# Will this change to a Trainium2 kernel pass its check?

The kernel runs 3 model parts in a row (cnx2, whispe, mpt1b) on the 8 cores of one Trainium2 chip. It is written with Tile and Bass and kept as a source tree under src/, which a build step joins into one file. The check builds it, runs it in the instruction-level simulator with the race detector on, and compares the outputs with a reference. The source before the change passes.

## The change

~~~diff
--- a/src/cnx2/down.py
+++ b/src/cnx2/down.py
@@ -1,8 +1,10 @@
 from src.cnx2.config import CHUNKS
 from src.common.partials import tile_sums
-def down(g, s, c, ready=None):
+def down(g, s, c, ready=None, only=None):
     t, pe = g.t, g.lanes.pe
     for n, tile in enumerate(CHUNKS[c]):
+        if only is not None and n != only:
+            continue
         half, at = tile // 3, tile % 3 * 128
         hid = t["hid1" + "ab"[half]]
         if ready:
--- a/src/mpt1b/cache.py
+++ b/src/mpt1b/cache.py
@@ -1,11 +1,12 @@
 from src.common.consts import BF
 from src.mpt1b.config import PER
-def flip(g, s, c):
+def flip(g, s, c, ring="flip", dve_too=True):
     t, L, nc = g.t, g.lanes, g.nc
     pe, act, dve, pool = L.all
     K, KT, n = t[f"K{c}"], t[f"KT{c}"], PER // 2
-    for half, (lane, copy) in enumerate(((dve, nc.vector.tensor_copy), (act, nc.scalar.copy))):
-        at, bank = g.rings["flip"].take(pe)
+    for half in range(2):
+        lane, copy = (dve, nc.vector.tensor_copy) if dve_too and half == 0 else (act, nc.scalar.copy)
+        at, bank = g.rings[ring].take(pe)
         ps = bank[:].bitcast(BF)
         blocks = ps.rearrange("p (b h q s) -> p b q h s", h=2, q=2, s=64)
         for i in range(2 * n):
@@ -14,6 +15,6 @@
         s.done(m, K, t["ident"], bank)
         lane.wait(m)
         m = lane.mark(copy(KT[:, half * n:half * n + n, :, :, :].rearrange("p b h q s -> p (b h q s)"), ps))
-        g.rings["flip"].give(at, m)
+        g.rings[ring].give(at, m)
         s.done(m, KT, bank)
 
--- a/src/schedule.py
+++ b/src/schedule.py
@@ -19,7 +19,7 @@
 from src.whispe.qkv import qkv
 def run(g):
     b = g.banks
-    g.rings = {"flip": Ring(*b[3:7]), "down1": Ring(*b[0:6]), "down2": Ring(*(b[i] for i in (2, 4, 5, 7, 0, 3, 6)))}
+    g.rings = {"flip": Ring(*b[3:7]), "late": Ring(b[3], b[7], b[0], b[4]), "down1": Ring(*b[0:6]), "down2": Ring(*(b[i] for i in (2, 4, 5, 7, 0, 3, 6)))}
     begin(g)
     layer_1(g)
     enter_whispe(g)
@@ -74,7 +74,7 @@
             down1.down(g, s, c, ready)
         down1.send(g, c)
     with L.section("cnx2.owned") as s:
-        down1.down(g, s, 3)
+        down1.down(g, s, 3, only=0)
         m = merge(g, s, False, b[6])
         m, _ = pair_norm(g, s, "_2", b[6][:], t["z2"], b[6], config2.EPS, [m], keep=t["y0"])
         to_whispe = t["z2"], pair_blocks, (b[7], b[0]), [((t["hs2a"], t["hs2b"]), t["cols2"], config2.COL_GA, config2.COL_BA)], ([m], [m])
@@ -87,10 +87,11 @@
         g.ex.gather(t["h2" + c][:], t["hs2" + c][:], "R p k c -> S p k R c", alone=(c == "b"))
     for h in range(2):
         g.ex.gather(t["yA"][:, h, :], t["y0"][64 * h:64 * h + 16, :], "R i c -> S (R i) c")
+    with L.section("whispe.gap") as s:
+        down1.down(g, s, 3, only=1)
+        for c in range(2, 6):
+            flip(g, s, c)
     down1.send(g, 3)
-    with L.section("whispe.gap") as s:
-        for c in range(2, 8):
-            flip(g, s, c)
     st.issue("load.o2", g.wo2[1:], after=[t["h2b"]])
     a = g.attention = Attention(g)
     with L.section("whispe.first") as s:
@@ -157,6 +158,9 @@
         to_channels(g, s, *to_mlp, chunks=(1,))
     for c in "ab":
         g.ex.gather(t["hm" + c][:], t["hsB" + c][:], "R p k c -> S p R k c")
+    with L.section("mpt1b.gap") as s:
+        for c in range(6, 8):
+            flip(g, s, c, ring="late", dve_too=False)
     st.issue("load.V2", g.V[2:] + load3.out_weights(g), after=[t["hmb"]])
 def next_token(g):
     t, b, L = g.t, g.banks, g.lanes
~~~

## Review

The diff moves the flips of c = 6 and 7 into a new mpt1b.gap section with a new ring named late, and splits down1.down for chunk 3 by the argument only. This look at src/schedule.py, which the diff changes, asks what runs between those places.

~~~text
$ cat -n src/schedule.py | sed -n '18,97p'
18	from src.whispe.oproj import oproj
19	from src.whispe.qkv import qkv
20	def run(g):
21	    b = g.banks
22	    g.rings = {"flip": Ring(*b[3:7]), "down1": Ring(*b[0:6]), "down2": Ring(*(b[i] for i in (2, 4, 5, 7, 0, 3, 6)))}
23	    begin(g)
24	    layer_1(g)
25	    enter_whispe(g)
26	    first_rows(g)
27	    own_rows(g)
28	    next_token(g)
29	    end(g)
30	def begin(g):
31	    nc, t, st = g.nc, g.t, g.stream
32	    st.issue("load.window", load1.window(g))
33	    st.issue("load.vectors1", load1.vectors(g), queue=nc.scalar)
34	    consts.identities(nc, t)
35	    with g.lanes.section("begin.warm") as s:
36	        warm(g, s, 3, g.banks[5], t["brows"], by="ones")
37	    st.issue("load.up1", load1.up_weights(g))
38	    g.K, g.V = load3.cache(g, "K"), load3.cache(g, "V")
39	    g.wo2, g.mlp2, g.w3 = load2.out_weights(g), load2.mlp(g), load3.weights(g)
40	    st.issue("load.down1", load1.down_weights(g) + load2.vectors(g) + load2.bias_rows(g) + load3.vectors(g))
41	def layer_1(g):
42	    t, b, st, L = g.t, g.banks, g.stream, g.lanes
43	    with L.section("cnx2.rows") as s:
44	        act_table(g, ACT.Gelu_apprx_tanh)
45	        m = norm1.norm(g, s, conv(g, s))
46	        norm1.channels(g, s, 0, m)
47	    with L.section("cnx2.rows2") as s:
48	        norm1.channels(g, s, 1, m)
49	    for c in range(2):
50	        norm1.send(g, c)
51	    with L.section("cnx2.gap") as s:
52	        warm(g, s, 14, b[7], t["wup1a"])
53	        fold(g, s)
54	        columns(g, s, t["rows2"], config2.N_COLS, b[0], t["cols2"])
55	    st.issue("load.K0", g.K[:5] + load1.residual(g, "xr1") + load2.qkv_weights(g), after=[t["h1b"]])
56	    consts.selections(g.nc, t)
57	    qkv3.slope_bias(g)
58	    with L.section("cnx2.up") as s:
59	        mix3.clear_weights(g, s)
60	        grn.sizes(g, s, up(g, s))
61	    grn.send(g)
62	    with L.section("cnx2.gap2") as s:
63	        flip(g, s, 0)
64	        flip(g, s, 1)
65	        columns(g, s, t["rows3"], 16, b[1], t["cols3"])
66	        warm(g, s, 4, b[7], t["wup1a"])
67	    st.issue("load.K5", g.K[5:] + g.wo2[:1], after=[t["allp1"]])
68	    for c in range(3):
69	        with L.section(f"cnx2.down{c}") as s:
70	            ready = None
71	            if c == 0:
72	                ready = grn.scale(g, s)
73	                act_table(g, ACT.Exp)
74	            down1.down(g, s, c, ready)
75	        down1.send(g, c)
76	    with L.section("cnx2.owned") as s:
77	        down1.down(g, s, 3)
78	        m = merge(g, s, False, b[6])
79	        m, _ = pair_norm(g, s, "_2", b[6][:], t["z2"], b[6], config2.EPS, [m], keep=t["y0"])
80	        to_whispe = t["z2"], pair_blocks, (b[7], b[0]), [((t["hs2a"], t["hs2b"]), t["cols2"], config2.COL_GA, config2.COL_BA)], ([m], [m])
81	        to_channels(g, s, *to_whispe, chunks=(0,))
82	    with L.section("cnx2.owned2") as s:
83	        to_channels(g, s, *to_whispe, chunks=(1,))
84	def enter_whispe(g):
85	    t, b, st, L = g.t, g.banks, g.stream, g.lanes
86	    for c in "ab":
87	        g.ex.gather(t["h2" + c][:], t["hs2" + c][:], "R p k c -> S p k R c", alone=(c == "b"))
88	    for h in range(2):
89	        g.ex.gather(t["yA"][:, h, :], t["y0"][64 * h:64 * h + 16, :], "R i c -> S (R i) c")
90	    down1.send(g, 3)
91	    with L.section("whispe.gap") as s:
92	        for c in range(2, 8):
93	            flip(g, s, c)
94	    st.issue("load.o2", g.wo2[1:], after=[t["h2b"]])
95	    a = g.attention = Attention(g)
96	    with L.section("whispe.first") as s:
97	        m_q, m_k, m_v = qkv(g, s)
~~~

Those lines showed flips of c = 2 to 7 in one section at lines 91-93, down1.down for chunk 3 at line 77, and down1.send(g, 3) at line 90. Lines 95-174 of src/schedule.py are to show what surrounds the new mpt1b.gap section.

~~~text
$ cat -n src/schedule.py | sed -n '95,174p'
95	    a = g.attention = Attention(g)
96	    with L.section("whispe.first") as s:
97	        m_q, m_k, m_v = qkv(g, s)
98	        a.scores(s, 0, m_q, m_k)
99	        a.largest(s, 0)
100	        a.soft(s, 0)
101	        a.scores(s, 1)
102	        a.scores(s, 2, m_v)
103	        a.weigh(s, 0)
104	        a.largest(s, 1)
105	        a.value(s, 0, m_v)
106	        a.keep(s, 0)
107	    a.send_first()
108	    g.root.collect("y0", t["y0"], 4)
109	    st.issue("load.w3", g.mlp2[:1] + g.w3[:1] + g.mlp2[1:] + g.w3[1:] + load1.residual(g, "xr1B"), after=[t["rmixA"]])
110	def first_rows(g):
111	    t, b, st, L, a = g.t, g.banks, g.stream, g.lanes, g.attention
112	    with L.section("whispe.attend") as s:
113	        a.soft(s, 1)
114	        a.largest(s, 2)
115	        a.scores(s, 3)
116	        for q in range(1, 7):
117	            a.soft(s, q + 1)
118	            a.weigh(s, q)
119	            if q < 6:
120	                a.largest(s, q + 2)
121	            if q > 1:
122	                a.value(s, q - 1)
123	            if q < 5:
124	                a.scores(s, q + 3)
125	            if q > 2:
126	                a.keep(s, q - 2)
127	            if q == 4:
128	                m_o = oproj(g, s, True, b[0])
129	        m_z, m_k = pair_norm(g, s, "_A", b[0][:], t["zA"], b[0], config2.EPS, [m_o], keep=t["x2A"])
130	        act_table(g, ACT.Gelu_apprx_tanh)
131	        a.weigh(s, 7)
132	        a.value(s, 6)
133	        a.keep(s, 5)
134	        to_channels(g, s, t["zA"], pair_blocks, (b[0], b[2]), [((t["hAa"], t["hAb"]), t["cols2"], config2.COL_GM, config2.COL_BM)], ([m_z, *m_k], [m_z, a.marks["exp", 5]]))
135	        a.value(s, 7)
136	        a.keep(s, 6)
137	        a.keep(s, 7)
138	    a.send()
139	    with L.section("whispe.mlpA") as s:
140	        fold3(g, s, "q", True)
141	        mlp_first.up_down(g, s, b[0], b[2:4])
142	    mlp_first.send(g)
143	    st.issue("load.V0", g.V[:2], after=[t["rypAb"]])
144	def own_rows(g):
145	    t, b, st, L = g.t, g.banks, g.stream, g.lanes
146	    with L.section("whispe.owned") as s:
147	        fold3(g, s, "k", False)
148	        oproj(g, s, False, b[4])
149	        mlp_first.owned(g, s, b[0])
150	    mlp_first.send_owned(g)
151	    with L.section("whispe.normB") as s:
152	        m, _ = pair_norm(g, s, "_B", b[4][:], t["zB"], b[4], config2.EPS, keep=t["x2B"])
153	        merge(g, s, True, b[7])
154	        to_mlp = t["zB"], pair_blocks, (b[5], b[6]), [((t["hsBa"], t["hsBb"]), t["cols2"], config2.COL_GM, config2.COL_BM)], ([m], [m])
155	        to_channels(g, s, *to_mlp, chunks=(0,))
156	    with L.section("whispe.normB2") as s:
157	        to_channels(g, s, *to_mlp, chunks=(1,))
158	    for c in "ab":
159	        g.ex.gather(t["hm" + c][:], t["hsB" + c][:], "R p k c -> S p R k c")
160	    st.issue("load.V2", g.V[2:] + load3.out_weights(g), after=[t["hmb"]])
161	def next_token(g):
162	    t, b, L = g.t, g.banks, g.lanes
163	    with L.section("mpt1b.queries") as s:
164	        act_table(g, ACT.Exp)
165	        m = mlp_first.total(g, s)
166	        m, _ = pair_norm(g, s, "_3", t["y1A"][:], t["z3"], t["y1A"], config3.EPS, [m])
167	        m = qkv3.channels(g, s, b[1:3], [m])
168	        qkv3.queries(g, s, b[0], m)
169	    g.root.collect("y0B", t["y0B"], 4)
170	    with L.section("mpt1b.scores") as s:
171	        m_w = fold3(g, s, "v", False)
172	        m = scores(g, s, b[1], b[2])
173	        m = *m, qkv3.values(g, s, b[3], m_w)
174	        act_table(g, ACT.Gelu_apprx_tanh)
~~~

Those lines showed banks 4, 0, 7, 5 and 6 passed in own_rows at lines 148-154, ahead of the new section's place, and load.w3 and load.V0 issued earlier. This grep asks where class Ring, section, partials.tile_sums and the K and KT tiles named in the diff are set across src/.

~~~text
$ grep -rnE 'class |def (section|take|give|done|open|mark|wait|need|tile_sums|issue|send|gather)\b|KT|"K\{|f"K|"K[0-9]|rings\[|tile_sums|partials' src
src/mpt1b/mix.py:38:def send(g):
src/mpt1b/plan.py:4:    **{f"K{c}": ("ks", 4096 * c, [128, PER, 2, 128], BF) for c in range(CHUNKS)},
src/mpt1b/plan.py:6:    **{f"KT{c}": ("kt", 4096 * c, [128, PER, 2, 2, 64], BF) for c in range(CHUNKS)},
src/mpt1b/cache.py:6:    K, KT, n = t[f"K{c}"], t[f"KT{c}"], PER // 2
src/mpt1b/cache.py:8:        at, bank = g.rings["flip"].take(pe)
src/mpt1b/cache.py:16:        m = lane.mark(copy(KT[:, half * n:half * n + n, :, :, :].rearrange("p b h q s -> p (b h q s)"), ps))
src/mpt1b/cache.py:17:        g.rings["flip"].give(at, m)
src/mpt1b/cache.py:18:        s.done(m, KT, bank)
src/mpt1b/scores.py:8:    caches = [t[f"KT{c}"] for c in range(8)]
src/mpt1b/out.py:18:def send(g):
src/cnx2/down.py:2:from src.common.partials import tile_sums
src/cnx2/down.py:10:        m = tile_sums(g, s, lambda k: hid[:, k, at:at + 128], t["wdn1"], g.rings["down1"], (t[f"yp1{c}"], n))
src/cnx2/down.py:12:def send(g, c):
src/cnx2/norm.py:25:def send(g, chunk):
src/cnx2/grn.py:15:def send(g):
src/cnx2/merge.py:2:from src.common.partials import add_terms
src/common/partials.py:1:def tile_sums(g, s, lhs, w, ring, out):
src/common/arena.py:20:class Arena:
src/common/stream.py:1:class Stream:
src/common/stream.py:10:    def issue(self, name, loads, after=(), queue=None):
src/common/order.py:2:class Lane:
src/common/order.py:5:    def mark(self, inst):
src/common/order.py:9:    def wait(self, *marks):
src/common/order.py:16:class Ring:
src/common/order.py:19:    def take(self, lane):
src/common/order.py:24:    def give(self, at, *marks):
src/common/order.py:26:class Section:
src/common/order.py:29:    def done(self, mark, *tensors):
src/common/order.py:34:class Lanes:
src/common/order.py:42:    def section(self, name):
src/common/root.py:11:class Root:
src/common/root.py:33:    def gather(self, name, src):
src/common/exchange.py:2:class Exchange:
src/common/exchange.py:12:    def gather(self, dst, src, pattern, sizes=None, alone=False):
src/whispe/mlp.py:2:from src.common.partials import add_terms, tile_sums
src/whispe/mlp.py:19:        m = tile_sums(g, s, lambda k: t["hid2"][:, k, tile * 128:(tile + 1) * 128], t["wdn2"], g.rings["down2"], (t[f"yp2{c}"], n))
src/whispe/mlp.py:21:def send(g, c):
src/whispe/mlp_first.py:23:def send(g):
src/whispe/attend.py:5:class Attention:
src/whispe/attend.py:78:    def send(self):
(43 lines in all)
~~~

The grep gave src/common/order.py for Lane, Ring and Section, src/mpt1b/plan.py lines 4 and 6 for the K and KT tiles in regions ks and kt, and src/common/partials.py line 1 for tile_sums. This look at src/common/order.py asks what take, give, done and section order, and for which tensors.

~~~text
$ cat -n src/common/order.py | sed -n '1,75p'
1	from contextlib import contextmanager
2	class Lane:
3	    def __init__(self, tc, engine, name):
4	        self.engine, self.sem, self.n, self.base = engine, tc.alloc_semaphore(name), 0, 0
5	    def mark(self, inst):
6	        inst.then_inc(self.sem, 1)
7	        self.n += 1
8	        return self, self.n
9	    def wait(self, *marks):
10	        need = {}
11	        for lane, n in marks:
12	            need[lane] = max(n, need.get(lane, 0))
13	        for lane, n in need.items():
14	            if n > lane.base:
15	                self.engine.wait_ge(lane.sem, n - lane.base)
16	class Ring:
17	    def __init__(self, *slots):
18	        self.slots, self.credits, self.n = slots, [()] * len(slots), 0
19	    def take(self, lane):
20	        at = self.n % len(self.slots)
21	        self.n += 1
22	        lane.wait(*self.credits[at])
23	        return at, self.slots[at]
24	    def give(self, at, *marks):
25	        self.credits[at] = marks
26	class Section:
27	    def __init__(self):
28	        self.table, self.tail = {}, []
29	    def done(self, mark, *tensors):
30	        lane, n = mark
31	        self.table.setdefault((lane.sem, n - lane.base), []).extend(t[:] for t in tensors)
32	    def last(self, lane, *tensors):
33	        self.tail.append((lane, tensors))
34	class Lanes:
35	    def __init__(self, tc):
36	        nc = tc.nc
37	        self.tc = tc
38	        self.pe, self.act, self.dve, self.pool = (
39	            Lane(tc, e, n) for e, n in ((nc.tensor, "pe"), (nc.scalar, "act"), (nc.vector, "dve"), (nc.gpsimd, "pool")))
40	        self.all = (self.pe, self.act, self.dve, self.pool)
41	    @contextmanager
42	    def section(self, name):
43	        s = Section()
44	        with self.tc.tile_critical(name=name, done=s.table):
45	            yield s
46	            for lane, tensors in s.tail:
47	                s.done((lane, lane.n), *tensors)
48	            for lane in self.all:
49	                if lane.n > lane.base:
50	                    s.done((lane, lane.n))
51	        for lane in self.all:
52	            lane.base = lane.n
~~~

The same grep named src/common/arena.py line 20 and plan lines 4 and 6, regions ks and kt. This grep asks where ks, kt, hid1, wdn1 and yp1 are placed, so that sharers of their bytes can be seen.

~~~text
$ grep -rnE '"(ks|kt|hid1[ab]?|wdn1|yp1[^"]*|up|wup1a)"|f"yp1|PER\b.*=|^CHUNKS' src
src/mpt1b/mix.py:31:            m = nc.tensor.matmul(b_m[:, 2 * b:2 * b + 2], caches[b // PER][:, b % PER, q, :], pT[:, q, b, :], start=(q == 0), stop=(q == 1))
src/mpt1b/config.py:4:CHUNKS = 8
src/mpt1b/config.py:5:PER = 64 // CHUNKS
src/mpt1b/plan.py:4:    **{f"K{c}": ("ks", 4096 * c, [128, PER, 2, 128], BF) for c in range(CHUNKS)},
src/mpt1b/plan.py:5:    **{f"V{c}": ("ks", 4096 * c, [128, PER, 2, 128], BF) for c in range(CHUNKS)},
src/mpt1b/plan.py:6:    **{f"KT{c}": ("kt", 4096 * c, [128, PER, 2, 2, 64], BF) for c in range(CHUNKS)},
src/mpt1b/scores.py:12:            m = nc.tensor.matmul(b_s[:, c:c + 1], caches[b // PER][:, b % PER, h, :, :].rearrange("p q s -> p (q s)"), t["qT3"][:, c:c + 1], start=True, stop=True)
src/cnx2/down.py:7:        hid = t["hid1" + "ab"[half]]
src/cnx2/down.py:10:        m = tile_sums(g, s, lambda k: hid[:, k, at:at + 128], t["wdn1"], g.rings["down1"], (t[f"yp1{c}"], n))
src/cnx2/down.py:11:        s.done(m, hid, t["wdn1"])
src/cnx2/down.py:13:    g.ex.scatter(g.t[f"yr1{c}"][:], g.t[f"yp1{c}"][:], "R (S i) t c -> S (R i) t c", sizes={"i": 16})
src/cnx2/grn.py:31:    for hid in (t["hid1a"], t["hid1b"]):
src/cnx2/config.py:6:CHUNKS = ((0, 1), (2,), (3,), (4, 5))
src/cnx2/plan.py:4:    "wup1a": ("wa", 0, [128, 4, 512], BF), "wup1b": ("wa", 4096, [128, 4, 512], BF), "wdn1": ("wa", 8192, [128, 4, 1024], BF),
src/cnx2/plan.py:5:    "xw": ("hd", 0, [124, 1024], BF), "hid1a": ("hd", 2048, [128, 4, 384], BF), "hid1b": ("hd", 5120, [128, 4, 384], BF),
src/cnx2/fold.py:4:        nc.vector.tensor_mul(t["wdn1"][:, m, :], t["wdn1"][:, m, :], t["ls1"][:])
src/cnx2/fold.py:6:    s.done(m, t["wdn1"], t["brows"], t["ls1"])
src/cnx2/up.py:6:    hid, sq = (t["hid1a"], t["hid1b"]), t["sq1"]
src/cnx2/up.py:8:    for part, (w, h1) in enumerate(((t["wup1a"], t["h1a"]), (t["wup1b"], t["h1b"]))):
src/cnx2/up.py:20:    s.last(pe, t["wup1a"], t["wup1b"], t["h1a"], t["h1b"], *b)
src/cnx2/load.py:15:    return [(t[n], [(t[n][:, k:k + 2, :], up[:, at + k:at + k + 2, :]) for k in (0, 2)]) for n, at in (("wup1a", 0), ("wup1b", 4))]
src/cnx2/load.py:19:    return [(t["wdn1"], [(t["wdn1"][:, k, :], down[:, k, :]) for k in range(4)]), (t["ls1"], [(t["ls1"][:], ls)])]
src/schedule.py:52:        warm(g, s, 14, b[7], t["wup1a"])
src/schedule.py:66:        warm(g, s, 4, b[7], t["wup1a"])
src/common/arena.py:8:    ("ks", 32768),
src/common/arena.py:9:    ("kt", 32768),
src/common/root.py:5:PLAN = {"land_y10": ("kt", 0, [128, 2, 1024], BF), "land_y11": ("kt", 4096, [128, 2, 1024], BF)}
src/whispe/config.py:3:CHUNKS = ((0, 1), (2,), (3,))
~~~

Region ks holds K and V tiles at the same offsets. Ring.take waits only for its own ring's credits (lines 19-23). Hazards: a bank shared by rings down1 and flip in whispe.gap; entry to late banks; K6, K7 held before V loads; send of yp1 chunk 3. This look asks which banks tile_sums takes and who copies.

~~~text
$ cat -n src/common/partials.py | sed -n '1,30p'
1	def tile_sums(g, s, lhs, w, ring, out):
2	    L, nc = g.lanes, g.nc
3	    for h, (lane, copy) in enumerate(((L.dve, nc.vector.tensor_copy), (L.act, nc.scalar.copy))):
4	        cols = slice(512 * h, 512 * h + 512)
5	        at, bank = ring.take(L.pe)
6	        for m in range(4):
7	            mm = nc.tensor.matmul(bank[:], lhs(m), w[:, m, cols], start=(m == 0), stop=(m == 3))
8	        mm = L.pe.mark(mm)
9	        lane.wait(mm)
10	        m = lane.mark(copy(out[0][:, out[1], cols], bank[:]))
11	        ring.give(at, m)
12	        s.done(mm, bank)
13	        s.done(m, bank, out[0])
14	    return mm
15	def add_terms(g, s, bank, places, terms, tensors):
16	    L, nc = g.lanes, g.nc
17	    for n, (lhs, rhs) in enumerate(terms):
18	        for h, rows in enumerate(places):
19	            m = nc.tensor.matmul(bank[rows, :], lhs(h), rhs(h, slice(512 * h, 512 * h + 512)), start=(n == 0), stop=(n == len(terms) - 1))
20	    m = L.pe.mark(m)
21	    s.done(m, bank, *tensors)
22	    return m
~~~

The grep named src/mpt1b/cache.py line 8 for the flip ring and the diff shows its new loop. This look at that file asks what the PE waits for before its first write to each flip bank, and which lane drains it.

~~~text
$ cat -n src/mpt1b/cache.py | sed -n '1,20p'
1	from src.common.consts import BF
2	from src.mpt1b.config import PER
3	def flip(g, s, c):
4	    t, L, nc = g.t, g.lanes, g.nc
5	    pe, act, dve, pool = L.all
6	    K, KT, n = t[f"K{c}"], t[f"KT{c}"], PER // 2
7	    for half, (lane, copy) in enumerate(((dve, nc.vector.tensor_copy), (act, nc.scalar.copy))):
8	        at, bank = g.rings["flip"].take(pe)
9	        ps = bank[:].bitcast(BF)
10	        blocks = ps.rearrange("p (b h q s) -> p b q h s", h=2, q=2, s=64)
11	        for i in range(2 * n):
12	            m = nc.tensor.transpose(blocks[:, i // 2, i % 2, :, :], K[:, half * n + i // 2, i % 2, :], t["ident"][:])
13	        m = pe.mark(m)
14	        s.done(m, K, t["ident"], bank)
15	        lane.wait(m)
16	        m = lane.mark(copy(KT[:, half * n:half * n + n, :, :, :].rearrange("p b h q s -> p (b h q s)"), ps))
17	        g.rings["flip"].give(at, m)
18	        s.done(m, KT, bank)
~~~

The grep named src/cnx2/down.py lines 7-13. This look asks whether down adds a wait of its own between its tile and whatever follows in the same section.

~~~text
$ cat -n src/cnx2/down.py | sed -n '1,16p'
1	from src.cnx2.config import CHUNKS
2	from src.common.partials import tile_sums
3	def down(g, s, c, ready=None):
4	    t, pe = g.t, g.lanes.pe
5	    for n, tile in enumerate(CHUNKS[c]):
6	        half, at = tile // 3, tile % 3 * 128
7	        hid = t["hid1" + "ab"[half]]
8	        if ready:
9	            pe.wait(*ready[half])
10	        m = tile_sums(g, s, lambda k: hid[:, k, at:at + 128], t["wdn1"], g.rings["down1"], (t[f"yp1{c}"], n))
11	        s.done(m, hid, t["wdn1"])
12	def send(g, c):
13	    g.ex.scatter(g.t[f"yr1{c}"][:], g.t[f"yp1{c}"][:], "R (S i) t c -> S (R i) t c", sizes={"i": 16})
~~~

In tile_sums, h=0 is drained by DVE and h=1 by ACT (lines 3-11), and down adds no wait after them; flip adds none to PE beyond take. The list of 43 was cut, so this grep asks for every user of a ring's take and of g.rings in src/, which fixes both rings' positions in whispe.gap.

~~~text
$ grep -rnE 'rings|\.take\(|\bRing\b|banks =|banks=|flip\(|down1\.down\(' src
src/mpt1b/cache.py:3:def flip(g, s, c):
src/mpt1b/cache.py:8:        at, bank = g.rings["flip"].take(pe)
src/mpt1b/cache.py:17:        g.rings["flip"].give(at, m)
src/main.py:30:            nc=nc, tc=tc, ins=ins, outs=outs, t=t, banks=arena.banks, lanes=Lanes(tc), stream=Stream(tc),
src/cnx2/down.py:10:        m = tile_sums(g, s, lambda k: hid[:, k, at:at + 128], t["wdn1"], g.rings["down1"], (t[f"yp1{c}"], n))
src/schedule.py:9:from src.common.order import Ring
src/schedule.py:22:    g.rings = {"flip": Ring(*b[3:7]), "down1": Ring(*b[0:6]), "down2": Ring(*(b[i] for i in (2, 4, 5, 7, 0, 3, 6)))}
src/schedule.py:63:        flip(g, s, 0)
src/schedule.py:64:        flip(g, s, 1)
src/schedule.py:74:            down1.down(g, s, c, ready)
src/schedule.py:77:        down1.down(g, s, 3)
src/schedule.py:93:            flip(g, s, c)
src/common/partials.py:5:        at, bank = ring.take(L.pe)
src/common/arena.py:25:        self.banks = [stack.enter_context(nc.psum_tensor(f"bank{i}", [128, 512], mybir.dt.float32)) for i in range(8)]
src/common/order.py:16:class Ring:
src/whispe/mlp.py:19:        m = tile_sums(g, s, lambda k: t["hid2"][:, k, tile * 128:(tile + 1) * 128], t["wdn2"], g.rings["down2"], (t[f"yp2{c}"], n))
src/whispe/attend.py:3:from src.common.order import Ring
src/whispe/attend.py:9:        self.score = Ring(b[3], b[4], b[2])
src/whispe/attend.py:10:        self.weight = Ring(*((t[f"P{i}"], t[f"mx{i}"], t[f"sm{i}"]) for i in range(2)))
src/whispe/attend.py:11:        self.turned = Ring((b[5], t["PT0"]), (b[6], t["PT1"]))
src/whispe/attend.py:12:        self.out = Ring(b[7], b[1])
src/whispe/attend.py:16:        at, bank = self.slot["S", q] = self.score.take(L.pe)
src/whispe/attend.py:24:        at, (P, mx, sm) = self.slot["P", q] = self.weight.take(self.g.lanes.dve)
src/whispe/attend.py:42:        turn, (bank, PT) = self.slot["PT", q] = self.turned.take(pe)
src/whispe/attend.py:57:        at, out = self.slot["O", q] = self.out.take(L.pe)
~~~

The remaining question is what tile_critical orders inside a section, since src/common/order.py line 44 opens every section with it. This grep in docs asks which pages and lines state what Tile does with the accesses inside a critical section.

~~~text
$ grep -rnE 'tile_critical|race detect|critical section|happens.before' docs
(library or docs, not printed)
~~~

With two takes per tile, tiles 0 to 5 give 12 takes on down1; tile 5 holds takes 10 and 11 (index 4, 5: b[4], b[5]). The docs grep pointed to programming-models/02-tile.md lines 118-140 on critical sections. This look there asks what orders instructions inside and at entry.

~~~text
$ cat -n docs/trainium-docs/programming-models/02-tile.md | sed -n '116,172p'
(library or docs, not printed)
~~~

The src grep pointed to src/common/arena.py line 25 for the banks and lines 8-9 for ks and kt. Moving the flips of c = 6, 7 keeps K6 and K7 longer while V6 and V7 share their ks offsets, so this look asks how the arena orders two tiles on the same bytes.

~~~text
$ cat -n src/common/arena.py | sed -n '1,60p'
1	from concourse import mybir
2	SIZE = 212480
3	REGIONS, _at = {}, 0
4	for _name, _bytes in (
5	    ("const", 8192),
6	    ("wa", 16384),
7	    ("wb", 38912),
8	    ("ks", 32768),
9	    ("kt", 32768),
10	    ("d", 14336),
11	    ("h1", 12288),
12	    ("hd", 8192),
13	    ("yr", 12288),
14	    ("s1", 12544),
15	    ("s2", 23808),
16	):
17	    REGIONS[_name] = (_at, _bytes)
18	    _at += _bytes
19	assert _at <= SIZE, _at
20	class Arena:
21	    def __init__(self, nc, stack):
22	        self.nc = nc
23	        stack.enter_context(nc.sbuf_tensor("arena", [128, SIZE], mybir.dt.uint8))
24	        self.base = nc.sbuf_base - SIZE
25	        self.banks = [stack.enter_context(nc.psum_tensor(f"bank{i}", [128, 512], mybir.dt.float32)) for i in range(8)]
26	    def place(self, name, region, at, shape, dtype):
27	        size = mybir.dt.size(dtype)
28	        for n in shape[1:]:
29	            size *= n
30	        start, room = REGIONS[region]
31	        assert at % 32 == 0 and at + size <= room, (name, at, size, room)
32	        return self.nc.alloc_sbuf_tensor_at(name, shape, dtype, offset=self.base + start + at)
33	    def place_all(self, plan):
34	        return {n: self.place(n, *where) for n, where in plan.items()}
~~~

Lines 118 and 149-169 of the Tile page leave order inside a section's body to the kernel. Lines 25-34 of arena.py place tiles by fixed offset and keep eight PSUM banks, with no ordering of their own. The question is whether the unguarded bank hand-over from ring down1 to ring flip in whispe.gap makes the changed kernel fail.

## Verdict

1. The change moves tile 5 of CHUNKS[3] from cnx2.owned into whispe.gap, ahead of flips 2-5; flips 6-7 go to mpt1b.gap.
2. partials.py lines 3-11: a tile takes two down1 slots, drained by DVE, then ACT. Four tiles precede in chunks 0-2 and one in owned, so tile 5 has takes 10 and 11; modulo 6 these are b[4] (DVE) and b[5] (ACT).
3. Flips 0 and 1 made four takes of ring flip, b[3:7]. Flip 2 takes b[3], b[4]; flip 3 takes b[5], b[6].
4. Before, a section boundary separated the rings, and Tile ordered the banks there. Now both share one body, where Tile adds no such waits (02-tile.md line 118).
5. Ring.take (order.py lines 19-23) waits for its own ring's credits. Those of flips 0 and 1 lie at or below lane.base, so line 14 emits nothing. PE's transposes into b[4] and b[5] are unordered with tile 5's DVE and ACT copies: this should fire.
6. Ring late: its four slots are each taken once, in a section without other users; the waits that Tile gives the body's instructions for earlier work on these banks cover the earlier users.
7. K6/K7 against V6/V7: same ks offsets, ordered as aliases (line 154), and load.V2 is issued after the new section.
8. Still open: whether a tile written between owned and gap overlies hid1b or wdn1 (plans not fully read), and queue blocking by later K6/K7 release. The race weighs most.

Forecast: data race.

## The check

~~~text
tile_stack_cnx2_whispe_mpt1b.py: 40 modules, 1310 lines
E   concourse.bass_interp.WorkerRaceCondition: Worker process crashed during simulation: 1 (exit code 1), 2 (exit code 1), 3 (exit code 1), 5 (exit code 1), 6 (exit code 1), 8 (exit code 1)
E   Worker 1 raised bass_rust.PsumBankConflict: PSUM bank conflict (core 0): PE WRITE(bank4) and the earlier DVE READ(bank4) both use PSUM bank 4, partitions 0-31, and nothing orders them: the earlier instruction is DVE instruction #115 and engine PE is only synchronized with DVE instructions through #110. Two engines may not access one 2048-byte PSUM bank within the same 32-partition quadrant at the same time, reads included and whether or not their bytes overlap (here partitions 0-127 on DVE and 0-127 on PE): the bank is one single-ported RAM per partition and the hardware does not arbitrate. On trn2 the NEFF runs to completion and NRT reports TRAINIUM_NC_ERROR_TYPE_PSUM_COLLISION (NRT_EXEC_COMPLETED_WITH_ERR, code 1004), a colliding read can return corrupted data and a colliding Activation or DVE write is mostly dropped; measured for every pairing of a PE write, an Activation read or write and a DVE read or write in one block, clean across quadrants and across banks. Order the two with a semaphore wait, or put them on different banks. (neuron-cc's scheduler fences such pairs, in a
E   Prior Instruction I-1058 : DVE TensorCopy wait:S[pe]>=35 out=[dt.bfloat16@timed_kernel/yp13_123_set+1024:[[2048, 128], [1, 512]]] in=[dt.float32@bank4_set:[[512, 128], [1, 512]]]  update:S[dve]++1 layer=timed_kernel
E   Current Instruction I-1075 :  PE Matmult out=[dt.bfloat16@bank4_set:[[1024, 128], [128, 2], [1, 64]]] in=[dt.bfloat16@timed_kernel/ident_94_set:[[128, 128], [1, 128]], dt.bfloat16@timed_kernel/K2_224_set+1024:[[2048, 128], [1, 128]]] start_tensor_calc=True stop_tensor_calc=True is_transpose=True tile_size=(128, 128) tile_position=(0, 0)  layer=timed_kernel
E   Prior READ AP: PhysicalAccessPattern(ap=[[512, 128], [1, 512]], offset=0, dtype=dt.float32, dynamic_ap_info=None, memref='bank4', memsetref='bank4_set', shape_register=None, bass_ap=None)
E   Current WRITE AP: PhysicalAccessPattern(ap=[[1024, 128], [128, 2], [1, 64]], offset=0, dtype=dt.bfloat16, dynamic_ap_info=None, memref='bank4', memsetref='bank4_set', shape_register=None, bass_ap=None)
E   Prior Instruction Traceback:
E     File "test_sim_stack_cnx2_whispe_mpt1b.py", line 1161, in test_tile_stack_cnx2_whispe_mpt1b
E       _rtest()
E     File "test_sim_stack_cnx2_whispe_mpt1b.py", line 867, in test_tile_stack_cnx2_whispe_mpt1b
E       _ret = tile_stack_cnx2_whispe_mpt1b_kernel(tc, ins, outs)
E     File "src/main.py:37, in tile_stack_cnx2_whispe_mpt1b_kernel
E       schedule__run(g)
E     File "src/schedule.py:25, in schedule__run
E       schedule__enter_whispe(g)
E     File "src/schedule.py:91, in schedule__enter_whispe
E       cnx2_down__down(g, s, 3, only=1)
E     File "src/cnx2/down.py:12, in cnx2_down__down
E       m = common_partials__tile_sums(g, s, lambda k: hid[:, k, at:at + 128], t["wdn1"], g.rings["down1"], (t[f"yp1{c}"], n))
E     File "src/common/partials.py:10, in common_partials__tile_sums
E       m = lane.mark(copy(out[0][:, out[1], cols], bank[:]))
E   Current Instruction Traceback:
E     File "test_sim_stack_cnx2_whispe_mpt1b.py", line 1161, in test_tile_stack_cnx2_whispe_mpt1b
E       _rtest()
E     File "test_sim_stack_cnx2_whispe_mpt1b.py", line 867, in test_tile_stack_cnx2_whispe_mpt1b
E       _ret = tile_stack_cnx2_whispe_mpt1b_kernel(tc, ins, outs)
E     File "src/main.py:37, in tile_stack_cnx2_whispe_mpt1b_kernel
E       schedule__run(g)
E     File "src/schedule.py:25, in schedule__run
E       schedule__enter_whispe(g)
E     File "src/schedule.py:93, in schedule__enter_whispe
E       mpt1b_cache__flip(g, s, c)
E     File "src/mpt1b/cache.py:13, in mpt1b_cache__flip
E       m = nc.tensor.transpose(blocks[:, i // 2, i % 2, :, :], K[:, half * n + i // 2, i % 2, :], t["ident"][:])
E   (The other workers' errors are in this exception's `raised`, and on stderr.)
1 failed
~~~

## Finding the cause

The run named bank4: tile 5's DVE copy against flip 2's transpose, with nothing ordering them. Left open earlier was whether tiles written between cnx2.owned and whispe.gap overlie hid1b or wdn1 (regions hd and wa). This grep asks for every tile placed in hd, wa or ks.

~~~text
$ grep -rnE '"(hd|wa|ks)", ' src
src/mpt1b/plan.py:4:    **{f"K{c}": ("ks", 4096 * c, [128, PER, 2, 128], BF) for c in range(CHUNKS)},
src/mpt1b/plan.py:5:    **{f"V{c}": ("ks", 4096 * c, [128, PER, 2, 128], BF) for c in range(CHUNKS)},
src/mpt1b/plan.py:7:    "wq3": ("wa", 0, [128, 16, 256], BF), "wk3": ("wa", 8192, [128, 16, 256], BF), "wv3": ("d", 0, [128, 16, 256], BF),
src/mpt1b/plan.py:9:    "rmix3": ("h1", 8192, [128, 8, 128], BF), "ry2": ("hd", 0, [128, 8, 128], BF),
src/cnx2/plan.py:4:    "wup1a": ("wa", 0, [128, 4, 512], BF), "wup1b": ("wa", 4096, [128, 4, 512], BF), "wdn1": ("wa", 8192, [128, 4, 1024], BF),
src/cnx2/plan.py:5:    "xw": ("hd", 0, [124, 1024], BF), "hid1a": ("hd", 2048, [128, 4, 384], BF), "hid1b": ("hd", 5120, [128, 4, 384], BF),
src/common/arena.py:6:    ("wa", 16384),
src/common/arena.py:8:    ("ks", 32768),
src/common/arena.py:12:    ("hd", 8192),
src/whispe/plan.py:11:    "rypAa": ("hd", 4096, [128, 256], BF), "rypAb": ("hd", 4608, [128, 256], BF), "rsA": ("hd", 5120, [128, 512], BF),
~~~

Tile 5 also reads its hidden tile and writes yp13, which send scatters. This grep asks which lines name yp1 and yr1 tiles, z2, hs2, h2 and yA, so a late reader can be seen.

~~~text
$ grep -rnE 'yp1|yr1|"z2"|"hs2|"h2|"yA"|"kt", ' src
src/mpt1b/plan.py:6:    **{f"KT{c}": ("kt", 4096 * c, [128, PER, 2, 2, 64], BF) for c in range(CHUNKS)},
src/cnx2/down.py:12:        m = tile_sums(g, s, lambda k: hid[:, k, at:at + 128], t["wdn1"], g.rings["down1"], (t[f"yp1{c}"], n))
src/cnx2/down.py:15:    g.ex.scatter(g.t[f"yr1{c}"][:], g.t[f"yp1{c}"][:], "R (S i) t c -> S (R i) t c", sizes={"i": 16})
src/cnx2/merge.py:9:            terms.append((lambda h, k=tile: t["sel"][:, k, :rows], lambda h, cols, c=c, n=n: t[f"yr1{c}"][:, n, cols]))
src/cnx2/merge.py:10:    used = [x] + [t[n] for n in ("ident", "pick", "brows", "sel")] + [t[f"yr1{c}"] for c in chunks]
src/cnx2/plan.py:20:ARRIVALS = ("h1a", "h1b", "allp1", "yr10", "yr11", "yr12", "yr13")
src/schedule.py:79:        m, _ = pair_norm(g, s, "_2", b[6][:], t["z2"], b[6], config2.EPS, [m], keep=t["y0"])
src/schedule.py:80:        to_whispe = t["z2"], pair_blocks, (b[7], b[0]), [((t["hs2a"], t["hs2b"]), t["cols2"], config2.COL_GA, config2.COL_BA)], ([m], [m])
src/schedule.py:87:        g.ex.gather(t["h2" + c][:], t["hs2" + c][:], "R p k c -> S p k R c", alone=(c == "b"))
src/schedule.py:89:        g.ex.gather(t["yA"][:, h, :], t["y0"][64 * h:64 * h + 16, :], "R i c -> S (R i) c")
src/schedule.py:95:    st.issue("load.o2", g.wo2[1:], after=[t["h2b"]])
src/common/arena.py:9:    ("kt", 32768),
src/common/root.py:5:PLAN = {"land_y10": ("kt", 0, [128, 2, 1024], BF), "land_y11": ("kt", 4096, [128, 2, 1024], BF)}
src/whispe/plan.py:8:    "h2a": ("h1", 0, [128, 4, 8, 64], BF), "h2b": ("h1", 4096, [128, 4, 8, 64], BF),
src/whispe/plan.py:10:    "yA": ("h1", 8192, [128, 2, 512], BF), "rmixA": ("h1", 10240, [128, 8, 64], BF), "rmix": ("h1", 11264, [128, 8, 64], BF),
src/whispe/plan.py:14:    "z2": ("s2", 2048, [128, 512], BF), "zA": ("s2", 3072, [128, 512], BF), "zB": ("s2", 2048, [128, 512], BF),
src/whispe/plan.py:15:    "hs2a": ("s2", 4096, [128, 4, 64], BF), "hs2b": ("s2", 4608, [128, 4, 64], BF),
src/whispe/plan.py:27:ARRIVALS = ("h2a", "h2b", "hma", "hmb", "yA", "rmixA", "rmix", "rypAa", "rypAb", "rsA", "yr20", "yr21", "yr22")
src/whispe/qkv.py:8:    for c, h in enumerate((t["h2a"], t["h2b"])):
src/whispe/qkv.py:18:    s.done(m_v, w, t["h2a"], t["h2b"], *b[:3])
src/whispe/oproj.py:5:    mix, res = (t["rmixA"], t["yA"]) if first else (t["rmix"], t["y0"])
~~~

The failing pair is one race; check.log holds the full output of the run. This grep asks whether other workers or other banks raised a different message in the same run.

~~~text
$ grep -rnE 'raised |Conflict|Race|uninitialized|potentially|[Ww]arn' check.log
353:E   concourse.bass_interp.WorkerRaceCondition: Worker process crashed during simulation: 1 (exit code 1), 2 (exit code 1), 3 (exit code 1), 5 (exit code 1), 6 (exit code 1), 8 (exit code 1)
354:E   Worker 1 raised bass_rust.PsumBankConflict: PSUM bank conflict (core 0): PE WRITE(bank4) and the earlier DVE READ(bank4) both use PSUM bank 4, partitions 0-31, and nothing orders them: the earlier instruction is DVE instruction #115 and engine PE is only synchronized with DVE instructions through #110. Two engi
~~~

Of the six crashed workers, these lines print the message of worker 1 alone, with the bank4 pair. The placements put hid1b (hd, from 5120) over whispe's arrivals rsA (hd, 5120), and rypAa, rypAb from 4096 over hid1a. Those are written by other cores, so src/common/exchange.py, named by an earlier grep, is read to see how a receiver's readiness is signalled.

~~~text
$ cat -n src/common/exchange.py | sed -n '1,55p'
1	GROUPS = [list(range(8))]
2	class Exchange:
3	    def __init__(self, cc):
4	        self.cc, self.next = cc, 0
5	    def slot(self):
6	        self.next += 1
7	        return self.cc.sems[self.next - 1]
8	    def _send(self, dst, src, alone=False, **how):
9	        sem = self.slot()
10	        inc = self.cc.remote_dma_broadcast_einops(dst, src, remote_sem=sem, **how)
11	        self.cc.wait_inc(sem, inc, acquire=[dst], block_collective=alone)
12	    def gather(self, dst, src, pattern, sizes=None, alone=False):
13	        self._send(dst, src, alone, repeat=pattern, sizes=sizes)
14	    def scatter(self, dst, src, pattern, sizes=None, alone=False):
15	        self._send(dst, src, alone, rearrange=pattern, sizes=sizes)
~~~

The earlier grep named src/cnx2/merge.py lines 9-10, which read yr1 tiles by chunk, and the diff now fills yp13 later than the merge in cnx2.owned. This look asks which chunks merge reads in the False call and in the True call.

~~~text
$ cat -n src/cnx2/merge.py | sed -n '1,20p'
1	from src.cnx2.config import CHUNKS
2	from src.common.partials import add_terms
3	def merge(g, s, rest, bank):
4	    t, L, nc = g.t, g.lanes, g.nc
5	    rows, at, chunks, x = (32, 64, (3,), t["xr1B"]) if rest else (64, 0, (0, 1, 2), t["xr1"])
6	    terms = [(lambda h: t["ident"][:96, at:at + rows], lambda h, cols: x[:, cols]), (lambda h: t["pick"][:, 0, :rows], lambda h, cols: t["brows"][:, cols])]
7	    for c in chunks:
8	        for n, tile in enumerate(CHUNKS[c]):
9	            terms.append((lambda h, k=tile: t["sel"][:, k, :rows], lambda h, cols, c=c, n=n: t[f"yr1{c}"][:, n, cols]))
10	    used = [x] + [t[n] for n in ("ident", "pick", "brows", "sel")] + [t[f"yr1{c}"] for c in chunks]
11	    m = add_terms(g, s, bank, [slice(rows * h, rows * h + rows) for h in range(2)], terms, used)
12	    if rest:
13	        L.act.wait(m)
14	        s.done(L.act.mark(nc.scalar.copy(t["y0B"][:], bank[:64, :])), bank, t["y0B"])
15	    return m
~~~

Merge with rest False reads chunks 0-2 and with rest True chunk 3 (line 5), and merge(g, s, True, b[7]) at schedule line 153 before the change comes after send(3), so yp13 is in time. src/main.py line 30 builds the objects; this look asks how the collective and its arrivals (ARRIVALS) make remote writes wait for a receiver.

~~~text
$ cat -n src/main.py | sed -n '1,45p'
1	from contextlib import ExitStack
2	from types import SimpleNamespace
3	from src.cnx2 import plan as plan1
4	from src.common import consts, root
5	from src.common.arena import Arena
6	from src.common.exchange import GROUPS, Exchange
7	from src.common.order import Lanes
8	from src.common.stream import Stream
9	from src.mpt1b import plan as plan3
10	from src.schedule import run
11	from src.whispe import plan as plan2
12	ALL = ("core_a", "core_b", "hbm")
13	def input_shard_spec():
14	    cols, rows, vec = (None, ALL), (ALL, None), (ALL,)
15	    return {
16	        "cnx2_w_up0": cols, "cnx2_b_up0": vec, "cnx2_grn0": vec, "cnx2_w_down0": rows,
17	        "whispe_w_q": cols, "whispe_b_q": vec, "whispe_w_k": cols, "whispe_b_k": vec, "whispe_w_v": cols, "whispe_b_v": vec,
18	        "whispe_w_up": cols, "whispe_b_up": vec, "whispe_w_down": rows,
19	        "mpt1b_w_q": cols, "mpt1b_w_k": cols, "mpt1b_w_v": cols, "mpt1b_slope": vec,
20	        "mpt1b_k_past": (None, ALL, None, None), "mpt1b_v_past": (None, ALL, None, None),
21	    }
22	def tile_stack_cnx2_whispe_mpt1b_kernel(tc, ins, outs):
23	    nc = tc.nc
24	    with ExitStack() as stack:
25	        arena = Arena(nc, stack)
26	        t = {}
27	        for plan in (consts.PLAN, plan1.PLAN, plan2.PLAN, plan3.PLAN, root.PLAN):
28	            t.update(arena.place_all(plan))
29	        g = SimpleNamespace(
30	            nc=nc, tc=tc, ins=ins, outs=outs, t=t, banks=arena.banks, lanes=Lanes(tc), stream=Stream(tc),
31	            pid=nc.sync.partition_id(), moves=nc.inline_tensor(consts.window_table(), name="moves"),
32	        )
33	        g.root = root.Root(g)
34	        stack.enter_context(tc.manual_schedule())
35	        arrivals = [t[n][:] for n in plan1.ARRIVALS + plan2.ARRIVALS + plan3.ARRIVALS + root.ARRIVALS] + g.root.arrivals()
36	        g.ex = Exchange(stack.enter_context(tc.collective(replica_groups=GROUPS, shared_outs=arrivals, sems=32)))
37	        run(g)
~~~

The patch is to place the down call in a section of its own in src/schedule.py, so that Tile orders the bank hand-over at the section's edge. This look at the changed file asks for the exact text of the lines around the changed sections.

~~~text
$ cat -n src/schedule.py | sed -n '74,98p'
74	            down1.down(g, s, c, ready)
75	        down1.send(g, c)
76	    with L.section("cnx2.owned") as s:
77	        down1.down(g, s, 3, only=0)
78	        m = merge(g, s, False, b[6])
79	        m, _ = pair_norm(g, s, "_2", b[6][:], t["z2"], b[6], config2.EPS, [m], keep=t["y0"])
80	        to_whispe = t["z2"], pair_blocks, (b[7], b[0]), [((t["hs2a"], t["hs2b"]), t["cols2"], config2.COL_GA, config2.COL_BA)], ([m], [m])
81	        to_channels(g, s, *to_whispe, chunks=(0,))
82	    with L.section("cnx2.owned2") as s:
83	        to_channels(g, s, *to_whispe, chunks=(1,))
84	def enter_whispe(g):
85	    t, b, st, L = g.t, g.banks, g.stream, g.lanes
86	    for c in "ab":
87	        g.ex.gather(t["h2" + c][:], t["hs2" + c][:], "R p k c -> S p k R c", alone=(c == "b"))
88	    for h in range(2):
89	        g.ex.gather(t["yA"][:, h, :], t["y0"][64 * h:64 * h + 16, :], "R i c -> S (R i) c")
90	    with L.section("whispe.gap") as s:
91	        down1.down(g, s, 3, only=1)
92	        for c in range(2, 6):
93	            flip(g, s, c)
94	    down1.send(g, 3)
95	    st.issue("load.o2", g.wo2[1:], after=[t["h2b"]])
96	    a = g.attention = Attention(g)
97	    with L.section("whispe.first") as s:
98	        m_q, m_k, m_v = qkv(g, s)
~~~

The last lines gave the text of whispe.gap at src/schedule.py lines 90-93; main.py lines 35-36 list arrivals as shared outputs but did not show how a sender waits for a receiver, so rsA over hid1b stays unproved. This patch gives tile 5 a section of its own; the question is whether the check then passes.

The message names PE's transpose for K2 (flip) writing bank4 against DVE's earlier copy of bank4 to yp13 at src/common/partials.py line 10. Tile 5 of chunk 3 has takes 10 and 11 of the six-slot ring down1, so b[4] and b[5]. Flip 2 has takes 4 and 5 of ring flip (b[3:7]), so its second half also takes b[4]. Ring.take waits only for the credits of its own ring; those of flip 0 lie below lane.base and emit no wait. PE does not wait for DVE's copy before that transpose. The diff's line down1.down(g, s, 3, only=1) inside whispe.gap put both rings in one section, where Tile does not order the body's own instructions against one another; before, the section boundary ordered them through the done table. Flip 3 likewise takes b[5] unordered with ACT's copy.

~~~diff
--- a/src/schedule.py
+++ b/src/schedule.py
@@ -87,8 +87,9 @@
         g.ex.gather(t["h2" + c][:], t["hs2" + c][:], "R p k c -> S p k R c", alone=(c == "b"))
     for h in range(2):
         g.ex.gather(t["yA"][:, h, :], t["y0"][64 * h:64 * h + 16, :], "R i c -> S (R i) c")
+    with L.section("cnx2.down3") as s:
+        down1.down(g, s, 3, only=1)
     with L.section("whispe.gap") as s:
-        down1.down(g, s, 3, only=1)
         for c in range(2, 6):
             flip(g, s, c)
     down1.send(g, 3)
~~~

The bank4 conflict should disappear, because Tile orders flip 2's writes to b[4] and flip 3's to b[5] after the copies that tile_sums lists in done. The check likely passes; the least certain point is the arrival of rsA over hid1b's bytes, which the lines read did not close.

~~~text
tile_stack_cnx2_whispe_mpt1b.py: 40 modules, 1311 lines
Relative error of output 0 in the simulator: 2.859e-03
Relative error of output 1 in the simulator: 4.537e-03
Relative error of output 2 in the simulator: 5.955e-03
1 passed
~~~

The fix was run again with one part left out at a time (lines of the changed kernel):
- src/schedule.py:90: needed; without it: E   concourse.bass_interp.WorkerFailure: Worker process crashed during simulation: 1 (exit code 1), 2 (exit code 1), 3 (exit code 1), 4 (exit code 1), 5 (exit code 1), 6 (exit code 1), 7 (exit code 1)
- src/schedule.py:91: not needed, the check passes without it.

What is left of the fix, which passes:

~~~diff
--- a/src/schedule.py
+++ b/src/schedule.py
@@ -87,6 +87,8 @@
         g.ex.gather(t["h2" + c][:], t["hs2" + c][:], "R p k c -> S p k R c", alone=(c == "b"))
     for h in range(2):
         g.ex.gather(t["yA"][:, h, :], t["y0"][64 * h:64 * h + 16, :], "R i c -> S (R i) c")
+    with L.section("cnx2.down3") as s:
+        down1.down(g, s, 3, only=1)
     with L.section("whispe.gap") as s:
         down1.down(g, s, 3, only=1)
         for c in range(2, 6):
~~~

## Why

In the changed whispe.gap, tile 5 of chunk 3 used b[4] and b[5] through ring down1, and flip 2 then took b[4] through ring flip. The check reported PsumBankConflict on that pair. Flip 3's use of b[5] is alike, but no printed message names it. With tile 5 in a section of its own, cnx2.down3, the check passed; the reduced patch, whose repeated call in whispe.gap takes b[0] and b[1], passed too. In these runs the hand-over of bank 4 from down1 to flip failed inside one section without a wait, and held across a section boundary.

Read before the verdict: src/schedule.py:18-97, src/schedule.py:95-174, src/common/order.py:1-75, src/common/partials.py:1-30, src/mpt1b/cache.py:1-20, src/cnx2/down.py:1-16, docs/trainium-docs/programming-models/02-tile.md:116-172, src/common/arena.py:1-60.
